# Will this change to a Trainium2 kernel pass its check?

The kernel runs 3 model parts in a row (bitnet, griffin, tinyllama) on the 8 cores of one Trainium2 chip. It is written with Tile and Bass and kept as a source tree under src/, which a build step joins into one file. The check builds it, runs it in the instruction-level simulator with the race detector on, and compares the outputs with a reference. The source before the change passes.

## The change

~~~diff
--- a/src/bitnet/attend.py
+++ b/src/bitnet/attend.py
@@ -71,6 +71,7 @@
         if i in (2, 5, 7):
             j = (2, 5, 7).index(i)
             k.marks["mix"] = k.ex.gather(k.ex.view("ex_a", OWN)[:, :, PARTS[j]], k.ar.sb("b_mix")[:, PARTS[j]])
+            k.marks[f"mix{j}"] = k.ex.last
     def score(i):
         us[i].score()
         weave.fill()
--- a/src/bitnet/out.py
+++ b/src/bitnet/out.py
@@ -16,6 +16,7 @@
         nc.vector.tensor_tensor(x2[j], ps[j][:], res[j], ALU.add)
         nc.vector.tensor_scalar(x2g[j], x2[j], k.cols.col("b_gm", j), None, ALU.mult)
         k.marks[f"x2_{j}"] = k.ex.gather(landing[:, :, PARTS[j]], x2g[j])
+        k.marks[f"sx2_{j}"] = k.ex.last
         nc.scalar.activation(sq[j], x2[j], ACT.Square)
     def pairs(j):
         w = ar.sb("b_wo")[:, :, j * P : j * P + P] if j < 2 else ar.sb("b_wox")
--- a/src/bitnet/qkv.py
+++ b/src/bitnet/qkv.py
@@ -13,6 +13,7 @@
         nc.vector.tensor_scalar(own[:m, :, b, :], src, ar.sb("b_stat")[:m, 3 + b : 4 + b], None, ALU.mult)
     for s in range(2):
         k.marks["kv"] = k.ex.gather(landing(k, s), own[:, s].rearrange("p b n -> p (b n)"))
+        k.marks[f"kv{s}"] = k.ex.last
 def landing(k, s):
     return k.ex.view("ex_b", 3 * KV_OWN, s * 8 * 3 * KV_OWN)
 def pick(k):
--- a/src/common/exchange.py
+++ b/src/common/exchange.py
@@ -21,8 +21,13 @@
         sem = self.free.pop(0)
         inc = self.cc.remote_dma_broadcast_einops(every, mine, remote_sem=sem, **pattern)
         sent = self.cc.last_trigger
+        self.last = sem
         self.cc.wait_inc(sem, inc, acquire=[every])
         return sent
+    def probe(self, sem):
+        with self.tc.tile_critical(done={}):
+            for i in range(1, 9):
+                self.tc.nc.tensor.wait_ge(sem.sem, 2 * i)
     def gather(self, every, mine):
         return self._send(every, mine, repeat="R p f -> S p R f")
     def scatter(self, every, mine):
--- a/src/griffin/enter.py
+++ b/src/griffin/enter.py
@@ -13,6 +13,7 @@
     norms.partial_sums(nc, ar, part, [ar.sb("g_sq")[:, at]], "g_stat")
     k.ex.stack(ar.sb("ex_p1")[:, at], part)
     k.marks["y0"] = k.ex.gather(k.ex.view("ex_b", OWN)[:, :, at], ar.sb("g_xg")[:, at])
+    k.marks[f"sy0_{j}"] = k.ex.last
 def rstd_sum(k):
     norms.rstd_sum(k.nc, k.ar, [k.ar.sb("ex_p1")[:, j * T : j * T + T] for j in range(2)], k.ar.sb("g_col")[:, 16:18], T, D, EPS, "g_stat")
 def rstd_spread(k):
--- a/src/griffin/gates.py
+++ b/src/griffin/gates.py
@@ -35,4 +35,5 @@
     nc.vector.tensor_tensor(mine[:, j * TH : (j + 1) * TH], trail[:, tokens(h)], ar.sb("g_side")[:, j, tokens(h)], ALU.mult)
     if j == 1:
         k.marks[f"g_{h}"] = k.ex.gather(k.ex.view("ex_a", OWN)[:, :, slot(h)], mine)
+        k.marks[f"sg_{h}"] = k.ex.last
 
--- a/src/schedule.py
+++ b/src/schedule.py
@@ -57,6 +57,8 @@
     weave.rest()
     weave.add(qkv.queries(k, 2))
     qkv.pick(k)
+    k.ex.probe(k.marks["kv0"])
+    k.ex.probe(k.marks["kv1"])
     weave.fill(2)
     qkv.turn_keys(k)
     rotate_second()
@@ -67,7 +69,11 @@
     k.stream.fine = True
     k.stream.run("b_wgu2", after="mix")
     consts.warm(k.nc, k.ar, "warm7", 6)
+    for j in range(3):
+        k.ex.probe(k.marks[f"mix{j}"])
     out.run(k)
+    k.ex.probe(k.marks["sx2_0"])
+    k.ex.probe(k.marks["sx2_1"])
     k.stream.run("b_wd", "b_wdt", "b_wdx", "b_wdtx", after="x2_1")
     up.pack_tails(k)
     consts.warm(k.nc, k.ar, "warm4", 2)
@@ -77,6 +83,8 @@
     down.run(k, enter.ready)
     k.stream.run("g_wo", after="y0")
     k.nc.scalar.preload_act_table(ACT.Gelu_apprx_tanh)
+    k.ex.probe(k.marks["sy0_0"])
+    k.ex.probe(k.marks["sy0_1"])
 def griffin(k):
     for h in range(2):
         proj.run(k, h)
@@ -86,6 +94,7 @@
         gates.run(k, h)
     k.stream.run("g_wd", after="g_1")
     for h in range(2):
+        k.ex.probe(k.marks[f"sg_{h}"])
         g_out.run(k, h)
     k.stream.run("t_k", "t_wk1", "t_wv", "t_wq", "t_v", after="x2b_1")
     down.rows(k)
~~~

## Review

The diff adds PE waits on exchange semaphores for values 2, 4 and on to 16, and stores the semaphores in k.marks. What does the exchange class do with its free list and acquire?

~~~text
$ cat -n src/common/exchange.py | sed -n '1,60p'
1	from src.common.arena import Item
2	from src.common.dims import BF, CORES, F32, GROUPS, P
3	from src.common.stages import LAST, LOAD
4	SENDS = 40
5	BUFFERS = {"ex_a": (P, 9216, BF), "ex_b": (P, 9216, BF), "ex_t": (48, 2560, BF), "ex_p0": (CORES, 320, F32), "ex_p1": (CORES, 512, F32)}
6	ITEMS = [Item(n, (p, c), t, LOAD, LAST) for n, (p, c, t) in BUFFERS.items()]
7	class Exchange:
8	    def __init__(self, tc, stack, arena):
9	        self.tc, self.scope, self.ar = tc, stack, arena
10	        self.bufs = [arena.sb(n)[:] for n in BUFFERS]
11	    def claim(self, buf):
12	        self.bufs.append(buf)
13	    def open(self):
14	        self.cc = self.scope.enter_context(self.tc.collective(replica_groups=GROUPS, shared_outs=self.bufs, sems=SENDS))
15	        self.free = list(self.cc.sems)
16	    def view(self, name, width, at=0, rows=None):
17	        buf = self.ar.sb(name)
18	        n = buf.shape[0] if rows is None else rows
19	        return buf[:n, at : at + CORES * width].rearrange("p (r f) -> p r f", r=CORES)
20	    def _send(self, every, mine, **pattern):
21	        sem = self.free.pop(0)
22	        inc = self.cc.remote_dma_broadcast_einops(every, mine, remote_sem=sem, **pattern)
23	        sent = self.cc.last_trigger
24	        self.cc.wait_inc(sem, inc, acquire=[every])
25	        return sent
26	    def gather(self, every, mine):
27	        return self._send(every, mine, repeat="R p f -> S p R f")
28	    def scatter(self, every, mine):
29	        return self._send(every, mine, rearrange="R p S f -> S p R f")
30	    def stack(self, every, mine):
31	        return self._send(every, mine, repeat="R p f -> S (R p) f")
~~~

Each send pops its own semaphore from a list of 40 and wait_inc is given the inc and the acquired view; what inc is worth was not shown. In what order do the probes stand with the sends in the schedule?

~~~text
$ cat -n src/schedule.py | sed -n '1,80p'
1	from src.bitnet import attend, down, load, norm_in, out, qkv, up
2	from src.common import consts
3	from src.common.dims import ACT
4	from src.common.weave import Weave
5	from src.griffin import down as g_down
6	from src.griffin import enter, gates, proj, rates
7	from src.griffin import load as g_load
8	from src.griffin import out as g_out
9	from src.griffin import up as g_up
10	from src.tinyllama import attend as t_attend
11	from src.tinyllama import cache, tables
12	from src.tinyllama import enter as t_enter
13	from src.tinyllama import load as t_load
14	from src.tinyllama import out as t_out
15	from src.tinyllama import qkv as t_qkv
16	def start(k):
17	    nc, stream = k.nc, k.stream
18	    for engine in (nc.vector, nc.scalar):
19	        k.read_index(engine)
20	    nc.scalar.preload_act_table(ACT.Exp)
21	    consts.make(nc, k.ar)
22	    load.clear(k)
23	    load.gains_in(k)
24	    stream.run("b_x0", "b_x1", "b_x2r", "b_wkv")
25	    stream.run("b_rope", queue="small")
26	    k.read_index(nc.sync, nc.gpsimd)
27	    consts.warm(nc, k.ar, "warm7", 30)
28	    stream.run("b_wq", "b_wqx", "b_xown", "b_xownb", "b_xext")
29	    load.gains(k)
30	    stream.run("b_wo")
31	    attend.masks(k)
32	def later_columns(k):
33	    g_load.columns(k)
34	    t_load.columns(k)
35	    k.cols.load("rows", "rows")
36	def tables_of_all(k):
37	    rates.columns(k)
38	    proj.zero_pad(k)
39	    proj.tap_matrices(k)
40	    tables.rotation(k)
41	    tables.masks(k)
42	    tables.zero_queries(k)
43	def bitnet(k):
44	    start(k)
45	    k.cols.turn("rows0", "warm7")
46	    norm_in.stats(k)
47	    norm_in.turn_x(k)
48	    norm_in.rstd(k)
49	    qkv.kv(k)
50	    later_columns(k)
51	    k.stream.run("b_wox", "b_wgu0", "b_wgu1", after="kv")
52	    norm_in.rope_tables(k)
53	    weave = Weave()
54	    weave.add(qkv.queries(k, 0))
55	    *second, rotate_second = qkv.queries(k, 1)
56	    weave.add(second)
57	    weave.rest()
58	    weave.add(qkv.queries(k, 2))
59	    qkv.pick(k)
60	    weave.fill(2)
61	    qkv.turn_keys(k)
62	    rotate_second()
63	    norm_in.residual(k)
64	    k.cols.turn("rows1", "b_s")
65	    attend.run(k, weave)
66	    k.cols.turn("rows", "b_s")
67	    k.stream.fine = True
68	    k.stream.run("b_wgu2", after="mix")
69	    consts.warm(k.nc, k.ar, "warm7", 6)
70	    out.run(k)
71	    k.stream.run("b_wd", "b_wdt", "b_wdx", "b_wdtx", after="x2_1")
72	    up.pack_tails(k)
73	    consts.warm(k.nc, k.ar, "warm4", 2)
74	    up.run(k)
75	    k.stream.run("g_wu", "g_wy", "g_wr", "g_wi", after="hid_2")
76	    tables_of_all(k)
77	    down.run(k, enter.ready)
78	    k.stream.run("g_wo", after="y0")
79	    k.nc.scalar.preload_act_table(ACT.Gelu_apprx_tanh)
80	def griffin(k):
~~~

The exchange lines leave open what wait_inc does with the semaphore. Which library files define wait_inc, the broadcast and tile_critical?

~~~text
$ grep -rnE 'def (wait_inc|remote_dma_broadcast_einops|tile_critical|wait_ge|collective|remote_dma_broadcast)\b|fn wait_inc' lib/concourse
(library or docs, not printed)
~~~

Schedule lines 59 to 79 show the bitnet probe places, after qkv.pick and after attend.run, out.run and down.run. The grep pointed to lib/concourse/tile.py line 727 for wait_inc. Which engine waits, for which value, and is anything subtracted afterwards?

~~~text
$ cat -n lib/concourse/tile.py | sed -n '720,799p'
(library or docs, not printed)
~~~

The library lines say that the marker executes nothing by default. Open hazards: a PE wait met by different senders, a critical block placed too early on PE, a semaphore reused or cleared. What do the docs say of tile_critical?

~~~text
$ grep -rnE 'tile_critical|[Ss]emaphore race|semaphore_race' docs
(library or docs, not printed)
~~~

For the PE wait met by different senders: which lines of the libraries report a semaphore race, or say which wait values different increments may meet?

~~~text
$ grep -rnE '[Ss]emaphore [Rr]ace|SemaphoreRace|sem_race|semaphore_race|intermediate value|racy wait|ambiguous' lib/concourse
(library or docs, not printed)
~~~

The schedule and exchange lines printed so far show no other tile_critical. Does any line in src use tile_critical, wait_ge, or the semaphores of the exchange in another way?

~~~text
$ grep -rnE 'tile_critical|wait_ge|\.sem\b|\.free\b|ex\.(last|cc)|\.sems|collective|Exchange\(' src
src/common/rank0.py:17:        self.sem = self.k.ex.free.pop(0)
src/common/rank0.py:18:        tc, cc = self.k.tc, self.k.ex.cc
src/common/rank0.py:24:                cc.remote_dma(out, in_, remote_sem=self.sem, pid=to.pnc, routing_id=to.rid, dma_engine_mask=_mask(arm.pa, to))
src/common/rank0.py:30:            k.ex.cc.wait_inc(self.sem, total, acquire=[self.rows[:, :]])
src/common/kit.py:18:        self.ex = Exchange(tc, stack, arena)
src/common/stream.py:18:        self.sems = {q: [k.tc.alloc_semaphore(f"{q}{i}", fresh=True) for i in range(n)] for q, n in RING.items()}
src/common/stream.py:35:        sem = self.sems[queue][self.turn[queue] % RING[queue]]
src/common/stream.py:37:        with tc.tile_critical(done={(sem, 16 * len(pieces)): [tile[:]]}) as section:
src/common/exchange.py:14:        self.cc = self.scope.enter_context(self.tc.collective(replica_groups=GROUPS, shared_outs=self.bufs, sems=SENDS))
src/common/exchange.py:15:        self.free = list(self.cc.sems)
src/common/exchange.py:21:        sem = self.free.pop(0)
src/common/pipeline.py:5:        self.sems = {e: k.tc.alloc_semaphore(f"{name}_{e}", fresh=True) for e in ("pe", "dve", "act")}
src/common/pipeline.py:7:        nc, sems = self.k.nc, self.sems
src/common/pipeline.py:13:        with self.k.tc.tile_critical(done={(sems[e], n): whole for e, n in counts.items() if n}):
src/common/pipeline.py:17:                    nc.tensor.wait_ge(sems[engine], count)
src/common/pipeline.py:22:                (nc.scalar if by_act(i) else nc.vector).wait_ge(sems["pe"], i + 1)
src/common/pipeline.py:31:        self.sems = {e: k.tc.alloc_semaphore(f"{name}_{e}", fresh=True) for e in ("dve", "act", "pool")}
src/common/pipeline.py:34:        engines, counts = {"dve": nc.vector, "act": nc.scalar, "pool": nc.gpsimd}, dict.fromkeys(self.sems, 0)
src/common/pipeline.py:37:                engines[e].wait_ge(self.sems[other], n)
src/common/pipeline.py:38:            emit(engines[e]).then_inc(self.sems[e], 1)
src/common/pipeline.py:41:        with self.k.tc.tile_critical(done=done):
src/common/pipeline.py:43:            done.update({(self.sems[e], n): [t[:] for t in tiles] for e, n in counts.items() if n})
~~~

The grep listed the tile_critical and wait_ge uses in src: stream.py, pipeline.py. The docs grep pointed to programming-models/02-tile.md lines 118 to 140. With an empty done, what orders a section against PE work around it?

~~~text
$ cat -n docs/trainium-docs/programming-models/02-tile.md | sed -n '112,185p'
(library or docs, not printed)
~~~

Item 10 of 02-tile.md says a section may run ahead of code that its wait needs, without an added dependency. The grep in lib pointed to lib/concourse/race_detector.pyi line 42 for the semaphore race class. Does this stub say which waits and increments the detector compares, or when an unordered pair counts as a race?

~~~text
$ cat -n lib/concourse/race_detector.pyi | sed -n '1,80p'
(library or docs, not printed)
~~~

The stub gave no rule for the semaphore race. The placing of a section without tensors is open too, and whether src forces an order was not shown by earlier lines. Which lines of src use manual_schedule, issue_after, no_sync_barrier, priorities or manual dependencies, which could hold a section in its place?

~~~text
$ grep -rnE 'manual_schedule|issue_after|no_sync_barrier|priority|add_manual_dep|TileContext|scheduler|race' src
src/schedule.py:117:    with k.tc.manual_schedule():
src/common/order.py:6:    tc.add_manual_dep(_inst(later), _inst(earlier).name, info, reason=reason)
~~~

In src, manual_schedule stands at schedule.py line 117 and add_manual_dep in common/order.py line 6. Does the region cover the whole body, so that PE keeps the probes in written order?

~~~text
$ cat -n src/schedule.py | sed -n '80,135p'
80	def griffin(k):
81	    for h in range(2):
82	        proj.run(k, h)
83	    k.nc.scalar.preload_act_table(ACT.Exp)
84	    k.stream.run("g_wm", "g_wg", after="u_0")
85	    for h in range(2):
86	        gates.run(k, h)
87	    k.stream.run("g_wd", after="g_1")
88	    for h in range(2):
89	        g_out.run(k, h)
90	    k.stream.run("t_k", "t_wk1", "t_wv", "t_wq", "t_v", after="x2b_1")
91	    down.rows(k)
92	    for h in range(2):
93	        g_up.run(k, h)
94	        if h == 1:
95	            down.send(k)
96	        g_down.project(k, h)
97	    t_load.double_keys(k)
98	    g_down.collect(k, 0, lambda k, j: None)
99	    g_down.rows(k, 0)
100	    cache.turn_keys(k, range(6))
101	    g_down.collect(k, 1, t_enter.ready)
102	    cache.turn_keys(k, range(6, 12))
103	    k.stream.run("t_wo", after="y1")
104	    k.sinks[0].store(k.outs[0])
105	    k.nc.scalar.preload_act_table(ACT.Exp)
106	def tinyllama(k):
107	    t_enter.mine(k)
108	    t_qkv.run(k)
109	    g_down.rows(k, 1)
110	    g_down.send(k)
111	    k.sinks[1].store(k.outs[1])
112	    t_attend.run(k)
113	    t_out.send_mix(k)
114	    t_out.project(k)
115	    t_out.finish(k)
116	def run(k):
117	    with k.tc.manual_schedule():
118	        bitnet(k)
119	        griffin(k)
120	        tinyllama(k)
~~~

Line 117 shows a manual schedule around all three phases. In 02-tile.md, past the lines already read, what does the region guarantee for sections inside it?

~~~text
$ cat -n docs/trainium-docs/programming-models/02-tile.md | sed -n '182,212p'
(library or docs, not printed)
~~~

Manual schedule keeps PE in the written order; the slot is popped once per send. The detector stub gave no comparison rule, so the judgement of a wait below the total stays open. How does the check on the changed kernel end?

## Verdict

1. The change adds exchange.py probe: an empty-done section in which PE waits for 2, 4 and on to 16 (2 * i, i from 1 to 8) on a slot of an earlier send.
2. Before, wait_inc in exchange.py line 24 announced the increment returned by the send in line 22 and executed nothing by itself.
3. Early placing: 02-tile.md item 10 says such a section may run ahead and hang. schedule.py line 117 puts all phases in a manual schedule, and each probe is written after its send. A cycle is unlikely.
4. Slot reuse: _send pops a slot from the free list (line 21) and rank0.py line 17 pops its own; the src grep shows no line that returns one. No second send meets the count.
5. Total: the increment per sender was not read; 16 is likely the full total for 8 cores at 2 each. A smaller total would hang. This stays open.
6. The weightiest risk: the slot is raised by 8 cores whose sends nothing orders. The waits for 2 to 14 lie below the likely total, so the increments of different cores can meet each of them. The detector rule was not read, so this is open and weighed as the likely failure: a semaphore race.

Forecast: semaphore race.

## The check

~~~text
tile_stack_bitnet_griffin_tinyllama.py: 45 modules, 1689 lines
E   concourse.bass_interp.WorkerRaceCondition: Worker process crashed during simulation: 3 (exit code 1), 4 (exit code 1), 5 (exit code 1), 7 (exit code 1)
E   Worker 3 raised bass_rust.SemaphoreRace: PE (I-594) waits for semaphore $116 collective_0_88 >= 2, which can be met by core 3 (I-461) (incremented it to 2) and also by core 2 (I-461) (incremented it to 8): on hardware the wait may pass after either.
E   (The other workers' errors are in this exception's `raised`, and on stderr.)
1 failed
~~~

## Finding the cause

The check ended in a SemaphoreRace on worker 3: PE waits for 2 on collective_0_88, which core 3 (to 2) and core 2 (to 8) can both meet. Which lines of src read the stored slots or call probe?

~~~text
$ grep -rnE 'ex\.last|self\.last|probe\(|marks' src
src/griffin/gates.py:37:        k.marks[f"g_{h}"] = k.ex.gather(k.ex.view("ex_a", OWN)[:, :, slot(h)], mine)
src/griffin/gates.py:38:        k.marks[f"sg_{h}"] = k.ex.last
src/griffin/down.py:16:    k.marks[f"y1_{h}"] = k.ex.scatter(landing(k, h), mine[:])
src/griffin/proj.py:56:    k.marks[f"u_{h}"] = k.ex.gather(k.ex.view("ex_b", OWN, 4096)[:, :, slot(h)], mine)
src/griffin/enter.py:15:    k.marks["y0"] = k.ex.gather(k.ex.view("ex_b", OWN)[:, :, at], ar.sb("g_xg")[:, at])
src/griffin/enter.py:16:    k.marks[f"sy0_{j}"] = k.ex.last
src/griffin/out.py:16:            k.marks[f"x2b_{h}"] = k.ex.gather(k.ex.view("ex_b", OWN)[:, :, slot(h)], mine)
src/schedule.py:60:    k.ex.probe(k.marks["kv0"])
src/schedule.py:61:    k.ex.probe(k.marks["kv1"])
src/schedule.py:73:        k.ex.probe(k.marks[f"mix{j}"])
src/schedule.py:75:    k.ex.probe(k.marks["sx2_0"])
src/schedule.py:76:    k.ex.probe(k.marks["sx2_1"])
src/schedule.py:86:    k.ex.probe(k.marks["sy0_0"])
src/schedule.py:87:    k.ex.probe(k.marks["sy0_1"])
src/schedule.py:97:        k.ex.probe(k.marks[f"sg_{h}"])
src/common/rank0.py:33:                wait_for(k.tc, copy, k.marks[after], "the exchange goes first")
src/common/kit.py:22:        self.marks = {}
src/common/stream.py:31:            wait_for(tc, section, self.k.marks[after], "the exchange goes first")
src/common/exchange.py:24:        self.last = sem
src/common/exchange.py:27:    def probe(self, sem):
src/tinyllama/enter.py:12:        k.marks["y1"] = k.ex.gather(k.ex.view("ex_b", 2 * B), ar.sb("t_xg")[:].rearrange("p j b -> p (j b)"))
src/bitnet/up.py:52:    k.marks[f"hid_{j}"] = k.ex.gather(landing[:, :, j * T : (j + 1) * T], hid)
src/bitnet/attend.py:73:            k.marks["mix"] = k.ex.gather(k.ex.view("ex_a", OWN)[:, :, PARTS[j]], k.ar.sb("b_mix")[:, PARTS[j]])
src/bitnet/attend.py:74:            k.marks[f"mix{j}"] = k.ex.last
src/bitnet/qkv.py:15:        k.marks["kv"] = k.ex.gather(landing(k, s), own[:, s].rearrange("p b n -> p (b n)"))
src/bitnet/qkv.py:16:        k.marks[f"kv{s}"] = k.ex.last
src/bitnet/out.py:18:        k.marks[f"x2_{j}"] = k.ex.gather(landing[:, :, PARTS[j]], x2g[j])
src/bitnet/out.py:19:        k.marks[f"sx2_{j}"] = k.ex.last
~~~

Which lines hold the loop and the slot, and is the increment returned by the send at hand where the slot is stored?

~~~text
$ cat -n src/common/exchange.py | sed -n '18,36p'
18	        n = buf.shape[0] if rows is None else rows
19	        return buf[:n, at : at + CORES * width].rearrange("p (r f) -> p r f", r=CORES)
20	    def _send(self, every, mine, **pattern):
21	        sem = self.free.pop(0)
22	        inc = self.cc.remote_dma_broadcast_einops(every, mine, remote_sem=sem, **pattern)
23	        sent = self.cc.last_trigger
24	        self.last = sem
25	        self.cc.wait_inc(sem, inc, acquire=[every])
26	        return sent
27	    def probe(self, sem):
28	        with self.tc.tile_critical(done={}):
29	            for i in range(1, 9):
30	                self.tc.nc.tensor.wait_ge(sem.sem, 2 * i)
31	    def gather(self, every, mine):
32	        return self._send(every, mine, repeat="R p f -> S p R f")
33	    def scatter(self, every, mine):
34	        return self._send(every, mine, rearrange="R p S f -> S p R f")
35	    def stack(self, every, mine):
36	        return self._send(every, mine, repeat="R p f -> S (R p) f")
~~~

The grep shows the stored slots are read by the probe calls in schedule.py, and exchange.py line 22 has the increment at hand. Does a single PE wait for that full increment clear the semaphore race?

The message names PE (I-594) on worker 3 waiting for collective_0_88 >= 2, met by core 3 (raised it to 2) and by core 2 (raised it to 8). The slot is raised by the cores' broadcasts of one gather (exchange.py line 22), and nothing orders one sender's increment against another's. The loop that the change added at lines 29 and 30 waits for 2 * i with i from 1 to 8. Its first wait is below the sum, so different increments can meet it, and on hardware PE may pass after either. A wait for the full increment of the send, which the broadcast returns as inc, needs every sender and so has one possible meaning. The patch stores inc with the slot and waits for it once, so PE still waits for the arrivals at the same places.

~~~diff
--- a/src/common/exchange.py
+++ b/src/common/exchange.py
@@ -21,13 +21,13 @@
         sem = self.free.pop(0)
         inc = self.cc.remote_dma_broadcast_einops(every, mine, remote_sem=sem, **pattern)
         sent = self.cc.last_trigger
-        self.last = sem
+        self.last = sem, inc
         self.cc.wait_inc(sem, inc, acquire=[every])
         return sent
-    def probe(self, sem):
+    def probe(self, sent):
+        sem, inc = sent
         with self.tc.tile_critical(done={}):
-            for i in range(1, 9):
-                self.tc.nc.tensor.wait_ge(sem.sem, 2 * i)
+            self.tc.nc.tensor.wait_ge(sem.sem, inc)
     def gather(self, every, mine):
         return self._send(every, mine, repeat="R p f -> S p R f")
     def scatter(self, every, mine):
~~~

The check likely passes: each probe waits once, for the full increment of a slot that one gather uses, so no part of the senders can meet it. The manual schedule keeps each probe behind the PE work that its send needs, so a deadlock is unlikely.

~~~text
tile_stack_bitnet_griffin_tinyllama.py: 45 modules, 1689 lines
Relative error of output 0 in the simulator: 5.188e-03
Relative error of output 1 in the simulator: 6.729e-03
Relative error of output 2 in the simulator: 6.807e-03
1 passed
~~~

The fix was run again with one part left out at a time (lines of the changed kernel):
- src/common/exchange.py:24: needed; without it: E   TypeError: cannot unpack non-iterable bass_rust.CollectiveSemaphoreHandle object
- src/common/exchange.py:27: needed; without it: E   AttributeError: 'tuple' object has no attribute 'sem'
- src/common/exchange.py:29: needed; without it: E   concourse.bass_interp.WorkerRaceCondition: Worker process crashed during simulation: 1 (exit code 1), 2 (exit code 1), 5 (exit code 1), 6 (exit code 1), 8 (exit code 1)

## Why

In src/common/exchange.py, the change's probe made PE wait on the slot of one broadcast for 2, 4 and on to 16. The check stopped with SemaphoreRace: on worker 3, PE's wait for collective_0_88 >= 2 could be met by core 3, which raised it to 2, and also by core 2, which raised it to 8. With one wait per probe, for the inc that the broadcast returns, the check passed; putting the loop back gave WorkerRaceCondition again. The runs do not isolate which of the loop's lower values race, since the message names only the wait for 2. In these runs, PE waits that began below a send's returned increment failed, while the full increment held, both as a single PE wait in the fix and as the value given to wait_inc in the source before the change.

Read before the verdict: src/common/exchange.py:1-60, src/schedule.py:1-80, lib/concourse/tile.py:720-799, docs/trainium-docs/programming-models/02-tile.md:112-185, lib/concourse/race_detector.pyi:1-80, src/schedule.py:80-135, docs/trainium-docs/programming-models/02-tile.md:182-212.
